# Will this change to a Trainium2 kernel pass its check?

The kernel runs 4 model parts in a row (lintf, samvit, mingru, tinystar) on the 8 cores of one Trainium2 chip. It is written with Tile and Bass and kept as a source tree under src/, which a build step joins into one file. The check builds it, runs it in the instruction-level simulator with the race detector on, and compares the outputs with a reference. The source before the change passes.

## The change

~~~diff
--- a/src/common/exchange.py
+++ b/src/common/exchange.py
@@ -28,8 +28,8 @@
     if last:
         trigger.wait_op(last[-1].sem, last[-1].count, "sem-ge")
     return _track(p, arrived, trigger.ins.remote_sem_inc(), dst, sent, pool.remote_dma_broadcast_local_sem_inc, src, ready)
-def gather(p, name, every, mine, ready, pattern="R p f -> S p R f"):
-    return _broadcast(p, name, every, mine, ready, repeat=pattern)
+def gather(p, name, every, mine, ready, pattern="R p f -> S p R f", **sizes):
+    return _broadcast(p, name, every, mine, ready, repeat=pattern, sizes=sizes or None)
 def scatter(p, name, out, mine, ready, pattern="R p S f -> S p R f", **sizes):
     return _broadcast(p, name, out, mine, ready, rearrange=pattern, sizes=sizes or None)
 def trigger(p):
--- a/src/common/slots.py
+++ b/src/common/slots.py
@@ -18,6 +18,8 @@
     return {n: p.nc.dram_tensor("gathered_" + n, list(s), BF16)[:, :] for n, s in OUTPUTS.items()}
 def by_rank(gathered):
     return gathered.rearrange("(r p) f -> r p f", r=8)
+def by_row(gathered):
+    return gathered.rearrange("(m r j) f -> m r j f", r=8, j=4)
 def by_fours(gathered):
     return gathered.rearrange("(m r j) f -> r m j f", r=8, j=4)
 
--- a/src/samvit/mlp.py
+++ b/src/samvit/mlp.py
@@ -53,7 +53,7 @@
     m = chain(p, out, steps, bank.free)
     bank.free = p.dve.after(m, xh).tensor_tensor(part, out, t("s.xh")[:, cols], ALU.add) if who == C.OWN else p.act.after(m).copy(part, out)
     return exchange.scatter(p, f"parts{c}{who}", t(f"s.parts{c}")[:, who, :], part, bank.free, "R (m S j) c -> S (R m j) c", m=4, j=4)
-def stage(p, heads):
+def stage(p, heads, release):
     t = p.t
     p.stream.unpark("m.vec", "t.vec")
     x1 = projected(p, heads)
@@ -61,10 +61,12 @@
     h2, xh = norm(p, x1)
     other = exchange.swap(p, "h2T", t("s.otherT"), t("s.h2T").rearrange("p k r -> p (k r)"), h2, xor=1)
     exchange.trigger(p)
+    release(other.ready)
     own = hidden_units(p, C.OWN, t("s.h2T"), h2, ORDER)
     first = [share(p, C.OWN, 0, own, xh)]
     others = hidden_units(p, C.OTHER, t("s.otherT").rearrange("p (k r) -> p k r", k=6), other.there)
+    first.append(share(p, C.OTHER, 0, others, xh))
+    last = [share(p, who, 1, hid, xh) for who, hid in ((C.OWN, own), (C.OTHER, others))]
     roots(p)
-    first.append(share(p, C.OTHER, 0, others, xh))
-    return first, [share(p, who, 1, hid, xh) for who, hid in ((C.OWN, own), (C.OTHER, others))]
+    return first, last
 
--- a/src/schedule.py
+++ b/src/schedule.py
@@ -58,18 +58,17 @@
             norm.roots(p)
             p.dve.after(states.here)
             rows = l_mlp.swap(p, 0, l_mlp.share(p, 0, side, parts[0]))
-            p.stream.through("s.up2", after=rows.ready)
+            p.stream.through("s.up0", after=rows.ready)
             rest = []
             qk = s_attend.stage(p, l_mlp.output(p, 0, rows), lambda: rest.append(l_mlp.share(p, 1, side, parts[1])))
             mT = s_scores.stage(p, qk)
             heads = exchange.swap(p, "heads", t("s.other"), t("s.mT").rearrange("p j r -> p (j r)"), mT)
             others = l_mlp.swap(p, 1, rest[0])
-            p.stream.through("t.kn0", after=heads.ready)
+            p.stream.through("s.down2", after=heads.ready)
             s_mlp.early(p, mT)
             p.dve.after(heads.here)
-            parts, tails = s_mlp.stage(p, heads)
+            parts, tails = s_mlp.stage(p, heads, lambda ready: p.stream.through("m.down", after=ready))
             p.stream.through("t.kn1", after=parts[1].ready)
-            t_keys.turn(p, range(0, 4), (6, 7, 4))
             ready = m_windows.ahead(p)
             piece = m_windows.stage(p, folds, ready, parts)
             p.act.engine.preload_act_table(FN.Silu)
@@ -82,30 +81,36 @@
             waves = (m_config.NEXT, m_config.LATER)
             for w in waves:
                 m_mlp.early(p, w, y1)
-            t_keys.turn(p, range(4, 8), (4, 5, 6))
+            t_keys.turn(p, range(0, 4), (4, 5, 6))
             warm.spin(p, 1, 2)
             g = m_scan.stage(p, pieces, ready)
             sent = [m_mlp.project(p, w, mark) for w, mark in zip(waves, g)]
             norm.roots(p)
             own = lambda rank: t("l.y")[:, 1 - rank // 4, :]
             exchange.to_first(p, "y0", [(slots.by_rank(p.gathered["y0"]), own)], y0)
-            t_keys.turn(p, range(8, 12), (4, 5, 1, 2))
+            t_keys.turn(p, range(4, 8), (4, 5, 1, 2))
+            warm.spin(p, 4, 2)
             sent = [m_mlp.norm(p, w, s) for w, s in zip(waves, sent)]
             p.act.engine.preload_act_table(FN.Silu)
+            warm.spin(p, 4, 4)
             shares = m_mlp.project_down(p, waves[0], m_mlp.hidden(p, waves[0], sent[0]), (p.act, p.dve))
-            p.stream.through("t.down", after=shares.ready)
+            p.stream.through("t.down", after=shares.here)
             hid = m_mlp.hidden(p, waves[1], sent[1])
             t_query.prepare(p, pieces.here)
             y2 = m_mlp.total(p, shares)
             rest = []
-            q, k, hT = t_query.stage(p, y2, lambda: rest.append(m_mlp.project_down(p, waves[1], hid, (p.act, p.act))))
-            outs = [(slots.by_fours(p.gathered[name]), lambda rank, name=name: t("m." + name)) for name in ("y1", "y2")]
-            mT = t_attend.stage(p, q, k, hT, lambda: exchange.to_first(p, "y1y2", outs, [y1, m_mlp.output(p, rest[0])]))
+            def behind_norm():
+                rest.append(m_mlp.project_down(p, waves[1], hid, (p.act, p.act)))
+                return t_keys.turn(p, range(8, 12), (5, 6), act=1)
+            q, k, hT = t_query.stage(p, y2, behind_norm)
+            exchange.to_first(p, "y1", [(slots.by_fours(p.gathered["y1"]), lambda rank: t("m.y1"))], y1)
             exchange.trigger(p)
+            mT = t_attend.stage(p, q, k, hT)
             h2 = t_mlp.project(p, mT)
             h2s = exchange.gather(p, "h2s", t("t.h2s"), t("t.h2T").rearrange("p k r -> p (k r)"), h2)
             for name in ("y1", "y2"):
                 p.foreign += [(m.sem, m.count, p.gathered[name]) for m in h2s.ready]
+            exchange.gather(p, "y2", slots.by_row(p.gathered["y2"]), t("m.y2"), m_mlp.output(p, rest[0]), "R (m j) f -> S m R j f", j=4)
             t_mlp.rows(p)
             warm.spin(p, 6, 2)
             part = t_mlp.stage(p, h2s)
--- a/src/tinystar/attend.py
+++ b/src/tinystar/attend.py
@@ -54,13 +54,12 @@
         d = p.dve.after(k).tensor_copy(t("t.mT")[64 * par : 64 * par + 64, :, :], by_seq[:, :, 6 * par : 6 * par + 6].rearrange("p b j -> p j b"))
     bank.free = d
     return d
-def stage(p, q, k, hT, gap):
+def stage(p, q, k, hT):
     groups = range(C.GROUPS)
     raw = [scores(p, g, q, k) for g in groups]
     tops = [highest(p, g, raw[g]) for g in groups]
     marks = [raised(p, g, tops[g]) for g in groups]
     v = new_rows(p, hT)
-    gap()
     by_keys = [weights(p, 0, marks[0])]
     for g in groups:
         if g < 2:
--- a/src/tinystar/keys.py
+++ b/src/tinystar/keys.py
@@ -1,6 +1,6 @@
 from src.common.turn import bf16
 def turn(p, seqs, banks, act=2):
-    t = p.t
+    t, marks = p.t, []
     ready = double(p, seqs)
     for n, b in enumerate(seqs):
         bank = p.bank[banks[n % len(banks)]]
@@ -11,6 +11,8 @@
             m = (lane if i == 2 else lane.quiet).transpose(dst[:, i * 128 : i * 128 + 128], src, t("ident"))
         out = t("t.kT")[:, b, :, :].rearrange("p i n -> p (i n)")
         bank.free = p.dve.after(m).tensor_copy(out, dst) if n % act else p.act.after(m).copy(out, dst)
+        marks.append(bank.free)
+    return marks
 def double(p, seqs):
     t, s = p.t, slice(seqs[0], seqs[-1] + 1)
     landed = p.stream.mark(*[f"t.kn{m}" for m in range(seqs[0] // 4, seqs[-1] // 4 + 1)])
--- a/src/tinystar/query.py
+++ b/src/tinystar/query.py
@@ -28,7 +28,7 @@
     x = t("m.yT")[:, :, 0:B]
     hT = norm(p, t("t.hT"), x, x, C.ORDER, C.GAIN_A, C.BIAS_A, y2)
     p.res = early(p, y2)
-    gap()
+    keys = gap()
     p.doubled = p.dve.after(p.stream.mark("t.wk")).tensor_copy(t("t.wk")[:, :, 1, :], t("t.wk")[:, :, 0, :])
     q, qb = None, p.bank[1]
     for j in range(6):
@@ -43,12 +43,12 @@
             dst, part = t("t.qq")[lo : lo + 64, :, first : first + 6], src[lo : lo + 64, :, :].rearrange("p k r -> p r k")
             marks.append(p.act.after(s, p.zeros).copy(dst, part) if src is swapped else p.dve.after(s, p.zeros).tensor_copy(dst, part))
     p.bank[0].free = marks
-    return marks, new_key(p, hT), hT
-def new_key(p, hT):
+    return marks, new_key(p, hT, keys), hT
+def new_key(p, hT, keys):
     t, kb = p.t, p.bank[2]
     wk = t("t.wk").rearrange("p k a e -> p k (a e)")
     k = chain(p, kb.ap[:, 0:B], cols_by(t("t.hT"), wk, tile(0)) + [bias_col(p, t("t.rows"), C.ROW_K, tile(0), B)], [hT, p.doubled, kb.free])
-    kb.free = p.act.after(k).copy(t("t.kT")[64:128, :, 2, 64], kb.ap[64:128, 0:B])
+    kb.free = p.act.after(k, keys).copy(t("t.kT")[64:128, :, 2, 64], kb.ap[64:128, 0:B])
     return kb.free
 def new_rows(p, hT):
     t, vb = p.t, p.bank[0]
~~~

## Review

The diff moves t_keys.turn batches later, drops one scratch bank list, changes stream.through marks and splits one y1y2 transfer in two. This read of src/schedule.py, the file with the largest hunks, asks what stands around those calls: which stages run between the turns, what is sent, and which marks each through names.

~~~text
$ cat -n src/schedule.py | sed -n '28,107p'
28	PLAN = [*consts.PLAN, *slots.PLAN, *l_plan.PLAN, *s_plan.PLAN, *m_plan.PLAN, *t_plan.PLAN]
29	def fill(p, core):
30	    s_small, s_weights = s_loads.batches(p, core)
31	    m_small, gates, m_weights = m_loads.batches(p)
32	    t_small, keys, values, t_first, t_late = t_loads.batches(p, core)
33	    for small in (s_small, m_small, t_small):
34	        p.stream.park(small)
35	    for batches in (s_weights, gates, m_weights, keys, t_first, values, t_late):
36	        p.stream.add(batches)
37	def run(tc, ins, outs):
38	    with ExitStack() as stack, tc.manual_schedule():
39	        p = Program(tc, ins, outs, PLAN, stack)
40	        t, nc = p.t, p.nc
41	        p.stream.add(l_loads.batches(p))
42	        side = nc.vector.snap(nc.vector.partition_id() // 4)
43	        p.gathered = slots.gathered(p)
44	        with p.section("stack"):
45	            p.stream.through("l.rows2")
46	            core = nc.sync.partition_id()
47	            fill(p, core)
48	            norm.roots(p)
49	            consts.make(p)
50	            nc.gpsimd.remote_dma_hostgen_rebase()
51	            k, mine = l_attend.stage(p)
52	            q, states = l_mix.summed(p, mine)
53	            s_attend.empty(p)
54	            folds = m_windows.prepare(p)
55	            p.stream.unpark("s.vec", "s.rows")
56	            p.stream.through("l.down1", after=states.ready)
57	            parts = l_mlp.stage(p, l_mix.stage(p, k, q, states), lambda: s_attend.ahead(p), lambda: s_attend.prepare(p))
58	            norm.roots(p)
59	            p.dve.after(states.here)
60	            rows = l_mlp.swap(p, 0, l_mlp.share(p, 0, side, parts[0]))
61	            p.stream.through("s.up2", after=rows.ready)
62	            rest = []
63	            qk = s_attend.stage(p, l_mlp.output(p, 0, rows), lambda: rest.append(l_mlp.share(p, 1, side, parts[1])))
64	            mT = s_scores.stage(p, qk)
65	            heads = exchange.swap(p, "heads", t("s.other"), t("s.mT").rearrange("p j r -> p (j r)"), mT)
66	            others = l_mlp.swap(p, 1, rest[0])
67	            p.stream.through("t.kn0", after=heads.ready)
68	            s_mlp.early(p, mT)
69	            p.dve.after(heads.here)
70	            parts, tails = s_mlp.stage(p, heads)
71	            p.stream.through("t.kn1", after=parts[1].ready)
72	            t_keys.turn(p, range(0, 4), (6, 7, 4))
73	            ready = m_windows.ahead(p)
74	            piece = m_windows.stage(p, folds, ready, parts)
75	            p.act.engine.preload_act_table(FN.Silu)
76	            pieces = exchange.gather(p, "pieces", t("m.pieces"), t("m.piece").rearrange("p k r -> p (k r)"), piece)
77	            p.stream.through("t.wq0", after=pieces.here)
78	            y0 = l_mlp.output(p, 1, others)
79	            y1 = m_windows.rows(p, tails)
80	            t_query.ahead(p)
81	            p.dve.after(p.stream.mark("t.vec")).tensor_scalar(t("t.eighth"), t("t.rows")[0:2, :], 0.125, None, ALU.mult)
82	            waves = (m_config.NEXT, m_config.LATER)
83	            for w in waves:
84	                m_mlp.early(p, w, y1)
85	            t_keys.turn(p, range(4, 8), (4, 5, 6))
86	            warm.spin(p, 1, 2)
87	            g = m_scan.stage(p, pieces, ready)
88	            sent = [m_mlp.project(p, w, mark) for w, mark in zip(waves, g)]
89	            norm.roots(p)
90	            own = lambda rank: t("l.y")[:, 1 - rank // 4, :]
91	            exchange.to_first(p, "y0", [(slots.by_rank(p.gathered["y0"]), own)], y0)
92	            t_keys.turn(p, range(8, 12), (4, 5, 1, 2))
93	            sent = [m_mlp.norm(p, w, s) for w, s in zip(waves, sent)]
94	            p.act.engine.preload_act_table(FN.Silu)
95	            shares = m_mlp.project_down(p, waves[0], m_mlp.hidden(p, waves[0], sent[0]), (p.act, p.dve))
96	            p.stream.through("t.down", after=shares.ready)
97	            hid = m_mlp.hidden(p, waves[1], sent[1])
98	            t_query.prepare(p, pieces.here)
99	            y2 = m_mlp.total(p, shares)
100	            rest = []
101	            q, k, hT = t_query.stage(p, y2, lambda: rest.append(m_mlp.project_down(p, waves[1], hid, (p.act, p.act))))
102	            outs = [(slots.by_fours(p.gathered[name]), lambda rank, name=name: t("m." + name)) for name in ("y1", "y2")]
103	            mT = t_attend.stage(p, q, k, hT, lambda: exchange.to_first(p, "y1y2", outs, [y1, m_mlp.output(p, rest[0])]))
104	            exchange.trigger(p)
105	            h2 = t_mlp.project(p, mT)
106	            h2s = exchange.gather(p, "h2s", t("t.h2s"), t("t.h2T").rearrange("p k r -> p (k r)"), h2)
107	            for name in ("y1", "y2"):
~~~

The lines show y1 and y2 leaving together in one to_first at line 103, before h2s at line 106; the diff sends y2 by gather after h2s while p.foreign at lines 107 and 108 still takes the marks of h2s. Reading src/common/exchange.py, which the diff edits: what does each transfer wait for, which semaphore does it raise, and what do ready, here and trigger mean?

~~~text
$ cat -n src/common/exchange.py | sed -n '1,80p'
1	from concourse.libnrt import CoreAddress, get_dma_mask_from_physical, logical_to_physical_core_id
2	from concourse.replica_groups import get_cc_xor_peer_info
3	from src.common.isa import GROUP
4	from src.common.lanes import Mark
5	CORES_PER_NODE = 128
6	TO_FIRST = 4 * 16 + 4 * 8
7	def engines(xor):
8	    return bin(get_cc_xor_peer_info(0, xor).peer_dma_mask).count("1")
9	class Sent:
10	    def __init__(self, here, there, ready):
11	        self.here, self.there, self.ready = here, there, ready
12	def _semaphores(p, name):
13	    return [p.tc.alloc_semaphore(f"{name}_{end}", fresh=True) for end in ("in", "out")]
14	def _track(p, arrived, n, dst, sent, m, src, ready):
15	    p.foreign += [(arrived, n, dst), (sent, m, src)]
16	    return Sent(Mark(sent, m), Mark(arrived, n), flat(ready))
17	def flat(marks):
18	    if isinstance(marks, (list, tuple)):
19	        return [m for part in marks for m in flat(part)]
20	    return [] if marks is None else [marks]
21	def _broadcast(p, name, dst, src, ready, **how):
22	    arrived, sent = _semaphores(p, name)
23	    pool, last = p.nc.gpsimd, flat(ready)
24	    p.pool.after(last[:-1])
25	    if not p.entered:
26	        how["bir_kernel_barrier"], p.entered = GROUP, True
27	    trigger = pool.remote_dma_broadcast_einops(dst, src, remote_sem=arrived, local_sem=sent, **how)
28	    if last:
29	        trigger.wait_op(last[-1].sem, last[-1].count, "sem-ge")
30	    return _track(p, arrived, trigger.ins.remote_sem_inc(), dst, sent, pool.remote_dma_broadcast_local_sem_inc, src, ready)
31	def gather(p, name, every, mine, ready, pattern="R p f -> S p R f"):
32	    return _broadcast(p, name, every, mine, ready, repeat=pattern)
33	def scatter(p, name, out, mine, ready, pattern="R p S f -> S p R f", **sizes):
34	    return _broadcast(p, name, out, mine, ready, rearrange=pattern, sizes=sizes or None)
35	def trigger(p):
36	    todo, p.put_off = p.put_off, []
37	    for arm in p.nc.gpsimd.switch_core_id(n=CORES_PER_NODE):
38	        for send in todo:
39	            send(arm)
40	def _wait(p, ready):
41	    for m in flat(ready):
42	        p.nc.gpsimd.wait_ge(m.sem, m.count)
43	def swap(p, name, theirs, mine, ready, xor=4):
44	    arrived, sent = _semaphores(p, name)
45	    def send(arm):
46	        peer = get_cc_xor_peer_info(arm.logical, xor)
47	        _wait(p, ready)
48	        p.nc.gpsimd.remote_dma(theirs, mine, remote_sem=arrived, local_sem=sent, pid=peer.peer_pid, routing_id=peer.peer_routing_id, dma_engine_mask=peer.peer_dma_mask)
49	    p.put_off.append(send)
50	    return _track(p, arrived, engines(xor), theirs, sent, engines(xor), mine, ready)
51	def share(p, name, slots, mine, ready):
52	    ends = [_semaphores(p, f"{name}{k}") for k in range(2)]
53	    sent = ends[0][1]
54	    def send(arm):
55	        peer, self_ = get_cc_xor_peer_info(arm.logical, 4), CoreAddress.from_physical(logical_to_physical_core_id(arm.logical))
56	        slot = 1 - arm.logical % 8 // 4
57	        _wait(p, ready)
58	        for pid, rid, mask in ((peer.peer_pid, peer.peer_routing_id, peer.peer_dma_mask), (self_.pnc, self_.rid, 0xFFFF & ~peer.peer_dma_mask)):
59	            p.nc.gpsimd.remote_dma(slots[slot], mine, remote_sem=ends[slot][0], local_sem=sent, pid=pid, routing_id=rid, dma_engine_mask=mask)
60	    p.put_off.append(send)
61	    n = engines(4)
62	    p.foreign += [(ends[k][0], n, slots[k]) for k in range(2)] + [(sent, 16, mine)]
63	    return [Mark(end[0], n) for end in ends], Mark(sent, 16)
64	def to_first(p, name, pieces, ready):
65	    arrived, sent = _semaphores(p, name)
66	    pool = p.nc.gpsimd
67	    def send(arm):
68	        rank = arm.logical % 8
69	        here, there = (logical_to_physical_core_id(k) for k in (arm.logical, arm.logical - rank))
70	        first, mask = CoreAddress.from_physical(there), get_dma_mask_from_physical(here, there)
71	        _wait(p, ready)
72	        for gathered, mine in pieces:
73	            pool.remote_dma(gathered[rank], mine(rank), remote_sem=arrived, local_sem=sent, pid=first.pnc, routing_id=first.rid, dma_engine_mask=mask)
74	        own = len(pieces) * bin(mask).count("1")
75	        if rank:
76	            pool.nop().then_inc(arrived, len(pieces) * TO_FIRST)
77	        if own < len(pieces) * 16:
78	            pool.nop().then_inc(sent, len(pieces) * 16 - own)
79	    p.put_off.append(send)
80	    for gathered, mine in pieces:
~~~

The lines show that Sent.ready holds the marks of the source data, here the local send count and there the arrivals; swap and to_first are put off until trigger, while gather runs at once on pool. Line 107 of src/schedule.py began the foreign entries for y1 and y2. Reading on there: who reads the gathered y1 and y2, and which arrivals does that reader wait for?

~~~text
$ cat -n src/schedule.py | sed -n '102,170p'
102	            outs = [(slots.by_fours(p.gathered[name]), lambda rank, name=name: t("m." + name)) for name in ("y1", "y2")]
103	            mT = t_attend.stage(p, q, k, hT, lambda: exchange.to_first(p, "y1y2", outs, [y1, m_mlp.output(p, rest[0])]))
104	            exchange.trigger(p)
105	            h2 = t_mlp.project(p, mT)
106	            h2s = exchange.gather(p, "h2s", t("t.h2s"), t("t.h2T").rearrange("p k r -> p (k r)"), h2)
107	            for name in ("y1", "y2"):
108	                p.foreign += [(m.sem, m.count, p.gathered[name]) for m in h2s.ready]
109	            t_mlp.rows(p)
110	            warm.spin(p, 6, 2)
111	            part = t_mlp.stage(p, h2s)
112	            shares = exchange.scatter(p, "shares", t("t.shares"), t("t.part"), part, "R p (S c) -> S p R c")
113	            exchange.gather(p, "all", t("t.all"), t("t.y"), t_total.stage(p, shares))
114	        with tc.If(core == 0):
115	            outputs.copy(p, p.outs[0], p.gathered["y0"], 8)
116	            outputs.copy(p, p.outs[1], p.gathered["y1"], 4)
117	            n = 8 * m_config.CRIT
118	            outputs.copy(p, p.outs[2][m_config.LENGTH - n :, :], p.gathered["y2"][:n, :], 3)
119	            outputs.copy(p, p.outs[2][: m_config.LENGTH - n, :], p.gathered["y2"][n:, :], 7)
120	        nc.scalar.dma_start(out=p.outs[3], in_=t("t.all").rearrange("p s c -> p (s c)"))
~~~

The diff's hunk for src/tinystar/keys.py makes turn return the marks of its copies; the hunk for src/schedule.py passes act=1 for the last batch. Reading that file as it stands before the change: which tiles does double write, which wait guards that write against earlier transposes, and what orders a copy into t.kT?

~~~text
$ cat -n src/tinystar/keys.py | sed -n '1,40p'
1	from src.common.turn import bf16
2	def turn(p, seqs, banks, act=2):
3	    t = p.t
4	    ready = double(p, seqs)
5	    for n, b in enumerate(seqs):
6	        bank = p.bank[banks[n % len(banks)]]
7	        dst = bf16(bank)[:, 0:384]
8	        for i in range(3):
9	            lane = p.pe.after(ready, p.stream.mark(f"t.kn{b // 4}"), bank.free)
10	            src = t("t.kn")[:, b, 2 * i : 2 * i + 2, :].rearrange("p j e -> p (j e)")
11	            m = (lane if i == 2 else lane.quiet).transpose(dst[:, i * 128 : i * 128 + 128], src, t("ident"))
12	        out = t("t.kT")[:, b, :, :].rearrange("p i n -> p (i n)")
13	        bank.free = p.dve.after(m).tensor_copy(out, dst) if n % act else p.act.after(m).copy(out, dst)
14	def double(p, seqs):
15	    t, s = p.t, slice(seqs[0], seqs[-1] + 1)
16	    landed = p.stream.mark(*[f"t.kn{m}" for m in range(seqs[0] // 4, seqs[-1] // 4 + 1)])
17	    return p.dve.after(landed).tensor_copy(t("t.kn")[64:128, s, 5, :], t("t.kn")[0:64, s, 5, :])
~~~

The diff's hunk for src/tinystar/query.py gives new_key the marks of the last turned keys and takes them from gap. Reading that file before the change: which banks do stage, new_key and new_rows use, what does gap stand between, and what ordered the new key column in t.kT after the copies of turn?

~~~text
$ cat -n src/tinystar/query.py | sed -n '1,62p'
1	from src.common.isa import ALU
2	from src.common.mm import bias_col, bias_row, chain, cols_by, rows_by
3	from src.common.norm import roots
4	from src.common.thin import layer_norm, over_rows, tile, view
5	from src.common.vectors import columns
6	from src.tinystar import config as C
7	from src.tinystar.residual import early
8	B = C.SEQS
9	def ahead(p):
10	    t, pool = p.t, p.pool
11	    m = columns(p, t("t.cols"), [(t("t.tall"), [tile(0)])], 3, p.stream.mark("t.vec"), p.act)
12	    bias = t("t.cols")[:, C.BIAS_Q : C.BIAS_Q + 6]
13	    p.bias_q = pool.after(m).tensor_scalar(bias, bias, C.SCALE, None, ALU.mult)
14	    pool.tensor_copy(t("t.swap")[:, 0:64], t("ident")[:, 64:128])
15	    pool.tensor_copy(t("t.swap")[:, 64:128], t("ident")[:, 0:64])
16	    p.voids = pool.memset(t("t.void"), C.VOID)
17	    p.prepared = pool.after(p.stream.mark("t.pick")).tensor_copy(t("t.sel"), t("t.pick"))
18	def prepare(p, free):
19	    pool, t = p.pool.after(free), p.t
20	    roots(p)
21	    p.zeros = pool.memset(t("t.qq"), 0.0)
22	def norm(p, out, x, xb, order, gain, bias, ready, x_ready=None):
23	    t, cols = p.t, p.t("t.cols")
24	    room = [t("t.c")[:, 0 : x.shape[1], :], t("t.sq")[:, 0 : x.shape[1], :], t("t.cg"), t("t.root")]
25	    return layer_norm(p, out, x, xb, order, cols[:, gain : gain + 6], cols[:, bias : bias + 6], room, C.EPS, p.bank[0], ready, x_ready)
26	def stage(p, y2, gap):
27	    t, cols = p.t, p.t("t.cols")
28	    x = t("m.yT")[:, :, 0:B]
29	    hT = norm(p, t("t.hT"), x, x, C.ORDER, C.GAIN_A, C.BIAS_A, y2)
30	    p.res = early(p, y2)
31	    gap()
32	    p.doubled = p.dve.after(p.stream.mark("t.wk")).tensor_copy(t("t.wk")[:, :, 1, :], t("t.wk")[:, :, 0, :])
33	    q, qb = None, p.bank[1]
34	    for j in range(6):
35	        q = chain(p, qb.ap[:, j * B : j * B + B], cols_by(t("t.hT"), t("t.wq"), tile(j)), [hT, p.stream.mark("t.wq0", "t.wq1"), qb.free])
36	    q = p.dve.after(q, p.bias_q).scalar_tensor_tensor(t("t.qT"), view(qb, 6, B), C.SCALE, over_rows(cols[:, C.BIAS_Q : C.BIAS_Q + 6], B), ALU.mult, ALU.add)
37	    qb.free = q
38	    s = chain(p, p.bank[0].ap[:, 0 : 6 * B], [(t("t.swap"), t("t.qT").rearrange("p k r -> p (k r)"))], [q, p.prepared, p.bank[0].free])
39	    swapped = view(p.bank[0], 6, B)
40	    marks = []
41	    for lo, even, odd in ((0, t("t.qT"), swapped), (64, swapped, t("t.qT"))):
42	        for first, src in ((0, even), (6, odd)):
43	            dst, part = t("t.qq")[lo : lo + 64, :, first : first + 6], src[lo : lo + 64, :, :].rearrange("p k r -> p r k")
44	            marks.append(p.act.after(s, p.zeros).copy(dst, part) if src is swapped else p.dve.after(s, p.zeros).tensor_copy(dst, part))
45	    p.bank[0].free = marks
46	    return marks, new_key(p, hT), hT
47	def new_key(p, hT):
48	    t, kb = p.t, p.bank[2]
49	    wk = t("t.wk").rearrange("p k a e -> p k (a e)")
50	    k = chain(p, kb.ap[:, 0:B], cols_by(t("t.hT"), wk, tile(0)) + [bias_col(p, t("t.rows"), C.ROW_K, tile(0), B)], [hT, p.doubled, kb.free])
51	    kb.free = p.act.after(k).copy(t("t.kT")[64:128, :, 2, 64], kb.ap[64:128, 0:B])
52	    return kb.free
53	def new_rows(p, hT):
54	    t, vb = p.t, p.bank[0]
55	    steps = rows_by(t("t.hT"), t("t.wv"), slice(0, 64)) + [bias_row(p, t("t.rows"), C.ROW_V, slice(0, 64), B)]
56	    v = chain(p, vb.ap[:B, 0:64], steps, [hT, vb.free, p.stream.mark("t.wv")])
57	    vb.free = p.dve.after(v).tensor_copy(t("t.vnew"), vb.ap[:B, 0:64])
58	    return vb.free
59	def new_values(p, v):
60	    t, marks = p.t, []
61	    for bank, seqs in ((0, range(0, 8)), (1, range(8, B))):
62	        for b in seqs:
~~~

Lines 116 to 119 copy gathered y1 and y2 after the section, but the wait itself was not shown. turn reads t.kn and writes t.kT after double; new_key overwrites one t.kT column. Hazards named: t.kn bytes reused before the later turn, bank reuse under warm.spin, and y2 landing late. Where are t.kn, t.kT, t.down, m.y2 and foreign placed or used?

~~~text
$ grep -rnE '["( ](t\.kn|t\.kT|t\.down|m\.y2|t\.void)|foreign|def spin|\.kn\{|"(kn|kT|y2|down)"|over=|["'"'"']t\.k' src
src/tinystar/query.py:16:    p.voids = pool.memset(t("t.void"), C.VOID)
src/tinystar/query.py:51:    kb.free = p.act.after(k).copy(t("t.kT")[64:128, :, 2, 64], kb.ap[64:128, 0:B])
src/tinystar/mlp.py:33:        steps = [(t("t.hid")[:, j, :], t("t.down")[:, j, C.COLS[c]], hid[j], p.stream.mark("t.down")) for j in range(3)]
src/tinystar/plan.py:15:        ("t.void", (1, 63), BF16),
src/tinystar/plan.py:18:        ("t.kn", (128, 12, 6, 64), BF16),
src/tinystar/plan.py:21:    *pack("w4", 18432, ("s_mlp", A), [("t.kT", (128, 12, 3, 128), BF16)]),
src/tinystar/plan.py:30:        ("t.down", (128, 3, 768), BF16),
src/tinystar/loads.py:40:        *cache(p, core, "k", t("t.kn")),
src/tinystar/loads.py:45:        *[deep("wo", "w_o", k, k + 2, f"wo{k // 2}") for k in (0, 2, 4)], deep("up", "w_up", 0, 6), Batch("t.down", [(t("t.down"), plain(i("w_down")))])]
src/tinystar/attend.py:14:            lane.quiet.matmul(pair[out, half, 0:384], t("t.qq")[lo : lo + 64, b, :], t("t.kT")[lo : lo + 64, b, :, :].rearrange("p i n -> p (i n)"), start=True, stop=True)
src/tinystar/attend.py:16:    return p.pe.after(p.voids).matmul(pair[:, 1, ODD:384], ones, t("t.void"), start=False, stop=True, skip_group_check=True)
src/tinystar/keys.py:9:            lane = p.pe.after(ready, p.stream.mark(f"t.kn{b // 4}"), bank.free)
src/tinystar/keys.py:10:            src = t("t.kn")[:, b, 2 * i : 2 * i + 2, :].rearrange("p j e -> p (j e)")
src/tinystar/keys.py:12:        out = t("t.kT")[:, b, :, :].rearrange("p i n -> p (i n)")
src/tinystar/keys.py:16:    landed = p.stream.mark(*[f"t.kn{m}" for m in range(seqs[0] // 4, seqs[-1] // 4 + 1)])
src/tinystar/keys.py:17:    return p.dve.after(landed).tensor_copy(t("t.kn")[64:128, s, 5, :], t("t.kn")[0:64, s, 5, :])
src/schedule.py:67:            p.stream.through("t.kn0", after=heads.ready)
src/schedule.py:71:            p.stream.through("t.kn1", after=parts[1].ready)
src/schedule.py:96:            p.stream.through("t.down", after=shares.ready)
src/schedule.py:102:            outs = [(slots.by_fours(p.gathered[name]), lambda rank, name=name: t("m." + name)) for name in ("y1", "y2")]
src/schedule.py:107:            for name in ("y1", "y2"):
src/schedule.py:108:                p.foreign += [(m.sem, m.count, p.gathered[name]) for m in h2s.ready]
src/schedule.py:118:            outputs.copy(p, p.outs[2][m_config.LENGTH - n :, :], p.gathered["y2"][:n, :], 3)
src/schedule.py:119:            outputs.copy(p, p.outs[2][: m_config.LENGTH - n, :], p.gathered["y2"][n:, :], 7)
src/common/slots.py:16:OUTPUTS = {"y0": (1024, 512), "y1": (512, 768), "y2": (320, 512)}
src/common/warm.py:1:def spin(p, bank, count, after=None):
src/common/exchange.py:15:    p.foreign += [(arrived, n, dst), (sent, m, src)]
src/common/exchange.py:62:    p.foreign += [(ends[k][0], n, slots[k]) for k in range(2)] + [(sent, 16, mine)]
src/common/exchange.py:81:        p.foreign += [(arrived, len(pieces) * TO_FIRST, gathered), (sent, len(pieces) * 16, mine(0))]
src/common/program.py:34:            self.foreign, self.put_off = [], []
src/common/program.py:38:            for sem, count, ap in self.foreign:
src/mingru/mlp.py:72:    bank.free = p.dve.after(m).tensor_copy(t("m.y2"), bf16(bank, C.ROWS)[:, 0:512])
src/mingru/plan.py:57:        ("m.y2", (40, 512), BF16),
~~~

The grep placed t.kn at src/tinystar/plan.py line 18 and t.kT at line 21 in pack w4, and p.foreign is walked at src/common/program.py line 38. Reading src/tinystar/plan.py from line 1: which tiles share bytes with t.kn and t.kT, and what comes after them in those bytes?

~~~text
$ cat -n src/tinystar/plan.py | sed -n '1,60p'
1	from src.common.arena import pack
2	from src.common.isa import BF16, F32
3	FIRST, A, M, S = "l_attend", "t_attend", "t_mlp", "t_sum"
4	PLAN = [
5	    *pack("const", 4608, ("s_attend", S), [
6	        ("t.cols", (128, 40), F32),
7	        ("t.tall", (39, 128), BF16),
8	        ("t.sel", (12, 96), BF16),
9	        ("t.swap", (128, 128), BF16),
10	    ]),
11	    *pack("const", 15616, (FIRST, S), [
12	        ("t.rows", (4, 768), BF16),
13	        ("t.eighth", (2, 768), BF16),
14	        ("t.pick", (12, 96), F32),
15	        ("t.void", (1, 63), BF16),
16	    ]),
17	    *pack("w4", 0, (FIRST, A), [
18	        ("t.kn", (128, 12, 6, 64), BF16),
19	        ("t.vn", (128, 12, 6, 64), BF16),
20	    ]),
21	    *pack("w4", 18432, ("s_mlp", A), [("t.kT", (128, 12, 3, 128), BF16)]),
22	    *pack("w1", 36864, ("m_scan", A), [
23	        ("t.wq", (128, 6, 768), BF16),
24	        ("t.wk", (128, 6, 2, 64), BF16),
25	        ("t.wv", (128, 6, 64), BF16),
26	    ]),
27	    *pack("w2", 20480, ("m_scan", S), [
28	        ("t.wo", (128, 6, 768), BF16),
29	        ("t.up", (128, 6, 384), BF16),
30	        ("t.down", (128, 3, 768), BF16),
31	    ]),
32	    *pack("act", 2048, (A, S), [
33	        ("t.c", (128, 6, 12), F32),
34	        ("t.sq", (128, 6, 12), BF16),
35	        ("t.cg", (128, 6, 12), F32),
36	        ("t.root", (128, 12), F32),
37	        ("t.hT", (128, 6, 12), BF16),
38	        ("t.xb", (128, 6, 12), BF16),
39	        ("t.qT", (128, 6, 12), BF16),
40	        ("t.vnew", (12, 64), BF16),
41	        ("t.top", (128, 3), F32),
42	        ("t.tot", (128, 3), F32),
43	        ("t.inv", (128, 3), F32),
44	        ("t.mT", (128, 6, 12), BF16),
45	        ("t.h2T", (128, 6, 12), BF16),
46	    ]),
47	    *pack("act", 4096, (A, S), [
48	        ("t.qq", (128, 12, 32), BF16),
49	        ("t.mix", (128, 3, 64), BF16),
50	        ("t.x1", (12, 768), BF16),
51	        ("t.hid", (128, 3, 96), BF16),
52	        ("t.res", (128, 6, 12), F32),
53	    ]),
54	    *pack("w2", 0, (A, S), [
55	        ("t.pr", (128, 3, 2, 384), BF16),
56	        ("t.prT", (128, 3, 6, 128), BF16),
57	    ]),
58	    *pack("w2", 9216, (M, S), [
59	        ("t.part", (96, 768), BF16),
60	        ("t.y", (96, 96), BF16),
~~~

The grep showed m.y2 written at src/mingru/mlp.py line 72 as a bfloat copy out of a bank, and project_down of both waves lives in that file. Reading src/mingru/mlp.py: which banks and tiles do project_down, total and output use, and what does output wait for?

~~~text
$ cat -n src/mingru/mlp.py | sed -n '16,78p'
16	    for h, (b, lane) in enumerate(zip(w.shares, lanes)):
17	        bank = p.bank[b]
18	        for i in range(2):
19	            m = chain(p, bank.ap[:, i * n : (i + 1) * n], steps(2 * h + i), [ready, bank.free])
20	        dst, src = out[:, :, 2 * h : 2 * h + 2, :].rearrange("p s k r -> p k s r"), bank.ap[:, 0 : 2 * n].rearrange("p (k s r) -> p k s r", k=2, s=8)
21	        bank.free = lane.after(m).copy(dst, src) if lane is p.act else lane.after(m).tensor_copy(dst, src)
22	        marks.append(bank.free)
23	    return exchange.scatter(p, f"m_{name}{w.tag}", t(f"m.{name}i{w.tag}"), out.rearrange("p s k r -> p (s k r)"), marks, "R p (S c) -> S p R c")
24	def project(p, w, g):
25	    t = p.t
26	    steps = lambda k: [(t("m.wo")[:, tile(k)], t("m.g" + w.tag).rearrange("p s r -> p (s r)"), p.stream.mark("m.wo"))]
27	    return shares(p, w, "o", steps, g, (p.act, p.dve))
28	def added(p, w, name, sent, bank, onto):
29	    t, out = p.t, bank.ap[:, 0 : 4 * w.rows]
30	    for r in range(8):
31	        lane = p.pe.after(sent.there, None if onto else bank.free)
32	        m = (lane if r == 7 else lane.quiet).matmul(out, t("ident"), t(f"m.{name}i{w.tag}")[:, r, :], start=r == 0 and not onto, stop=r == 7, skip_group_check=True)
33	    return m
34	def norm(p, w, sent):
35	    t, bank = p.t, p.bank[w.residual]
36	    x1, own = view(bank, 4, w.rows), t("m.h2" + w.tag)
37	    m = added(p, w, "o", sent, bank, onto=True)
38	    sq = p.act.after(m).activation(t("m.sq" + w.tag), x1, FN.Square)
39	    gain = t("m.cols")[:, C.GAIN_M : C.GAIN_M + 4]
40	    h2 = rms_norm(p, own, x1, t("m.sq" + w.tag), gain, (t("m.xg" + w.tag), t("m.root" + w.tag)), C.EPS, p.bank[w.sums], sq)
41	    sent = exchange.gather(p, "m_h2" + w.tag, t("m.hi" + w.tag), own.rearrange("p k r -> p (k r)"), h2)
42	    if w is C.LATER:
43	        bank.free = p.x1 = p.dve.after(m).tensor_copy(t("m.x1" + w.tag), x1)
44	    return sent
45	def hidden(p, w, sent):
46	    t, n = p.t, 8 * w.rows
47	    x, sg, hid = t("m.hi" + w.tag).rearrange("p s (k r) -> p k s r", k=4), t("m.sg" + w.tag), t("m.hid" + w.tag).rearrange("p t r -> p (t r)")
48	    gb, ub = (p.bank[b] for b in w.hidden)
49	    for bank, name in ((gb, "m.gate"), (ub, "m.up")):
50	        for i in range(2):
51	            steps = [(t(name)[:, k, C.UNITS * i : C.UNITS * i + C.UNITS], x[:, k, :, :]) for k in range(4)]
52	            m = chain(p, bank.ap[: C.UNITS, i * n : (i + 1) * n], steps, [sent.there, p.stream.mark(name), bank.free])
53	        if bank is gb:
54	            gb.free = g = p.act.after(m).activation(sg, gb.ap[: C.UNITS, 0 : 2 * n], FN.Silu)
55	    ub.free = p.dve.after(m, g).tensor_tensor(hid, ub.ap[: C.UNITS, 0 : 2 * n], sg, ALU.mult)
56	    return ub.free
57	def project_down(p, w, hid, lanes):
58	    t = p.t
59	    steps = lambda k: [(t("m.down")[:, i, tile(k)], t("m.hid" + w.tag)[:, i, :], p.stream.mark("m.down")) for i in range(2)]
60	    return shares(p, w, "d", steps, hid, lanes)
61	def total(p, sent):
62	    w = C.NEXT
63	    bank = p.bank[w.residual]
64	    m = added(p, w, "d", sent, bank, onto=True)
65	    bank.free = p.dve.after(m).tensor_copy(p.t("m.yT")[:, :, 0 : w.rows], view(bank, 4, w.rows))
66	    return bank.free
67	def output(p, sent):
68	    t, w, bank = p.t, C.LATER, p.bank[1]
69	    m = added(p, w, "d", sent, bank, onto=False)
70	    m = bank.free = p.dve.after(m, p.x1).tensor_tensor(t("m.yT")[:, :, w.first :], view(bank, 4, w.rows), t("m.x1" + w.tag), ALU.add)
71	    m = rows_again(p, bank, t("m.yT"), m)
72	    bank.free = p.dve.after(m).tensor_copy(t("m.y2"), bf16(bank, C.ROWS)[:, 0:512])
73	    return bank.free
~~~

The grep showed p.foreign set at line 34 and walked at line 38 of src/common/program.py. Reading that file: what does the walk do with each semaphore, count and access pattern, how does p.act.after or a bank hold marks, and what do the y1 and y2 entries at src/schedule.py line 108 add?

~~~text
$ cat -n src/common/program.py | sed -n '1,70p'
1	from contextlib import contextmanager
2	from src.common.arena import Arena
3	from src.common.lanes import EPOCH, Lane
4	from src.common.stream import Stream
5	class Bank:
6	    def __init__(self, ap):
7	        self.ap, self.free = ap, None
8	class Program:
9	    def __init__(self, tc, ins, outs, plan, stack):
10	        self.tc, self.nc = tc, tc.nc
11	        nc = tc.nc
12	        self.ins = {k: v[tuple(slice(None) for _ in v.shape)] for k, v in ins.items()}
13	        self.outs = [v[:, :] for v in outs]
14	        engines = dict(pe=nc.tensor, act=nc.scalar, dve=nc.vector, pool=nc.gpsimd)
15	        self.lanes = {k: Lane(k, e, tc.alloc_semaphore("lane_" + k)) for k, e in engines.items()}
16	        self.pe, self.act, self.dve, self.pool = (self.lanes[k] for k in engines)
17	        self.arena = Arena(tc, plan, stack)
18	        self.pairs = self.arena.pairs
19	        self.bank = [Bank(self.pairs[i // 2][:, i % 2, :]) for i in range(8)]
20	        self.stream = Stream(self)
21	        self.entered = False
22	    def t(self, name):
23	        return self.arena.ap(name)
24	    @contextmanager
25	    def section(self, name):
26	        done = {}
27	        EPOCH[0] += 1
28	        with self.tc.tile_critical(name=name, done=done):
29	            for lane in self.lanes.values():
30	                lane.begin()
31	            for bank in self.bank:
32	                bank.free = None
33	            self.stream.begin()
34	            self.foreign, self.put_off = [], []
35	            yield
36	            assert not self.put_off, f"{name}: sends without their trigger()"
37	            self.stream.finish(done)
38	            for sem, count, ap in self.foreign:
39	                done.setdefault((sem, count), []).append(whole(ap))
40	            for lane in self.lanes.values():
41	                assert lane.covered, f"{name}: the last instructions of {lane.name} raise nothing"
42	                if lane.count:
43	                    done.setdefault((lane.sem, lane.count), []).extend(whole(a) for a in lane.touched.values())
44	def whole(ap):
45	    t = ap.tensor
46	    return t[tuple(slice(None) for _ in t.shape)]
~~~

The walk adds every foreign count to the section's done map; output uses bank 1 after the m.di tile of LATER arrives; packs show t.kn and t.kT live to t_attend. Hazard left: banks 5 and 6 in behind_norm and bank 1 in the later output, against accumulations held in src/tinystar. From the lines of early, scores and project: which banks do they hold, and with which free marks?

~~~text
$ grep -rnE 'bank\[|pairs|\.free|def (early|project|rows|stage|scores|new_values|raised|weights|highest)|p\.res' src/tinystar
src/tinystar/query.py:25:    return layer_norm(p, out, x, xb, order, cols[:, gain : gain + 6], cols[:, bias : bias + 6], room, C.EPS, p.bank[0], ready, x_ready)
src/tinystar/query.py:26:def stage(p, y2, gap):
src/tinystar/query.py:30:    p.res = early(p, y2)
src/tinystar/query.py:33:    q, qb = None, p.bank[1]
src/tinystar/query.py:35:        q = chain(p, qb.ap[:, j * B : j * B + B], cols_by(t("t.hT"), t("t.wq"), tile(j)), [hT, p.stream.mark("t.wq0", "t.wq1"), qb.free])
src/tinystar/query.py:37:    qb.free = q
src/tinystar/query.py:38:    s = chain(p, p.bank[0].ap[:, 0 : 6 * B], [(t("t.swap"), t("t.qT").rearrange("p k r -> p (k r)"))], [q, p.prepared, p.bank[0].free])
src/tinystar/query.py:39:    swapped = view(p.bank[0], 6, B)
src/tinystar/query.py:45:    p.bank[0].free = marks
src/tinystar/query.py:48:    t, kb = p.t, p.bank[2]
src/tinystar/query.py:50:    k = chain(p, kb.ap[:, 0:B], cols_by(t("t.hT"), wk, tile(0)) + [bias_col(p, t("t.rows"), C.ROW_K, tile(0), B)], [hT, p.doubled, kb.free])
src/tinystar/query.py:51:    kb.free = p.act.after(k).copy(t("t.kT")[64:128, :, 2, 64], kb.ap[64:128, 0:B])
src/tinystar/query.py:52:    return kb.free
src/tinystar/query.py:54:    t, vb = p.t, p.bank[0]
src/tinystar/query.py:56:    v = chain(p, vb.ap[:B, 0:64], steps, [hT, vb.free, p.stream.mark("t.wv")])
src/tinystar/query.py:57:    vb.free = p.dve.after(v).tensor_copy(t("t.vnew"), vb.ap[:B, 0:64])
src/tinystar/query.py:58:    return vb.free
src/tinystar/query.py:59:def new_values(p, v):
src/tinystar/query.py:63:            lane = p.pe.after(v, p.bank[bank].free)
src/tinystar/query.py:64:            out = p.bank[bank].ap[64:65, (b % 8) * 64 : (b % 8) * 64 + 64]
src/tinystar/query.py:70:    src = p.bank[bank].ap[64:65, 0 : 64 * len(seqs)].rearrange("p (b e) -> p b e", e=64)
src/tinystar/query.py:72:    p.bank[bank].free = p.act.after(m, p.stream.mark("t.vn0", "t.vn1", "t.vn2")).copy(dst, src)
src/tinystar/query.py:73:    return p.bank[bank].free
src/tinystar/total.py:3:def stage(p, shares):
src/tinystar/total.py:4:    t, n, bank = p.t, C.TOTAL, p.bank[0]
src/tinystar/total.py:6:    m = chain(p, out, [(t("ident")[:n, :n], t("t.shares")[:, r, :]) for r in range(8)], [shares.there, bank.free])
src/tinystar/mlp.py:10:def project(p, mT):
src/tinystar/mlp.py:11:    t, bank = p.t, p.bank[TURNED]
src/tinystar/mlp.py:14:    xb = p.dve.after(m, p.res).tensor_tensor(t("t.xb"), product, t("t.res"), ALU.add)
src/tinystar/mlp.py:15:    bank.free = p.dve.tensor_tensor(t("t.cg"), product, t("t.res"), ALU.add)
src/tinystar/mlp.py:16:    h2 = norm(p, t("t.h2T"), t("t.cg"), t("t.xb"), range(6), C.GAIN_M, C.BIAS_M, xb, bank.free)
src/tinystar/mlp.py:19:def rows(p):
src/tinystar/mlp.py:20:    t, bank = p.t, p.bank[2]
src/tinystar/mlp.py:22:    bank.free = x1 = p.act.after(m).copy(t("t.x1"), bf16(bank, B)[:, 0:768])
src/tinystar/mlp.py:26:        chain(p, out, steps, p.bank[4 + c].free, part="first")
src/tinystar/mlp.py:27:def stage(p, h2s):
src/tinystar/attend.py:7:def scores(p, g, q, k):
src/tinystar/attend.py:8:    t, pair = p.t, p.pairs[1 + g]
src/tinystar/attend.py:13:            lane = p.pe.after(q, k, p.bank[2 + 2 * g].free, p.bank[3 + 2 * g].free)
src/tinystar/attend.py:17:def highest(p, g, m):
(62 lines in all)
~~~

Scores wait for the free marks of banks 2 to 7, the lines of t_mlp set bank marks, and t.res is a tile, so bank holds look guarded; the 62-line list was cut. src/tinystar/plan.py and src/mingru/plan.py place tiles by pack. Asked here: which packs hold m.y2, m.yT, m.x1 and m.di, until when, and does spin wait for its bank?

~~~text
$ grep -rnE '^ +\*?pack\("(act|w[0-9])", .*\b(M|S|A|"t_[a-z]+")\)|^ +\*?\[?\(f?"m\.(y|x1|di|down)|in range\(count|after, .*bank|bank\]\.free, after|(A, M|FIRST|LAST).* = "' src
src/tinystar/plan.py:3:FIRST, A, M, S = "l_attend", "t_attend", "t_mlp", "t_sum"
src/tinystar/plan.py:17:    *pack("w4", 0, (FIRST, A), [
src/tinystar/plan.py:21:    *pack("w4", 18432, ("s_mlp", A), [("t.kT", (128, 12, 3, 128), BF16)]),
src/tinystar/plan.py:22:    *pack("w1", 36864, ("m_scan", A), [
src/tinystar/plan.py:27:    *pack("w2", 20480, ("m_scan", S), [
src/tinystar/plan.py:32:    *pack("act", 2048, (A, S), [
src/tinystar/plan.py:47:    *pack("act", 4096, (A, S), [
src/tinystar/plan.py:54:    *pack("w2", 0, (A, S), [
src/tinystar/plan.py:58:    *pack("w2", 9216, (M, S), [
src/samvit/plan.py:3:FIRST, A, M = "l_attend", "s_attend", "s_mlp"
src/samvit/plan.py:13:    *pack("w2", 0, (FIRST, M), [
src/samvit/plan.py:22:    *pack("w4", 18432, (FIRST, A), [("s.hank", (128, 6, 224), BF16)]),
src/samvit/plan.py:23:    *pack("act", 0, (A, M), [
src/samvit/plan.py:27:    *pack("act", 4096, (A, M), [
src/samvit/plan.py:36:    *pack("act", 11392, (A, A), [
src/samvit/plan.py:40:    *pack("act", 11392, (M, M), [
src/common/warm.py:5:    for i in range(count):
src/common/warm.py:6:        lane = p.pe.after(after, p.bank[bank].free)
src/common/consts.py:4:FIRST, LAST = "l_attend", "t_sum"
src/mingru/plan.py:3:FIRST, A, G, M, T = "l_attend", "m_scan", "m_gates", "m_mlp", "t_attend"
src/mingru/plan.py:15:    *pack("w3", 0, (FIRST, M), [
src/mingru/plan.py:22:        ("m.down", (96, 2, 512), BF16),
src/mingru/plan.py:30:        ("m.di" + tag, (128, 8, 4 * n), BF16),
src/mingru/plan.py:34:        ("m.x1" + tag, (128, 4, n), F32),
src/mingru/plan.py:39:    *pack("act", 2048, (A, M), [
src/mingru/plan.py:46:    *pack("act", 5120, (A, M), [
src/mingru/plan.py:56:        ("m.yT", (128, 4, 40), BF16),
src/mingru/plan.py:57:        ("m.y2", (40, 512), BF16),
src/lintf/plan.py:3:A, M, SAMVIT, LAST = "l_attend", "l_mlp", "s_mlp", "m_mlp"
src/lintf/plan.py:13:    *pack("w1", 0, (A, M), [
src/lintf/plan.py:23:    *pack("w1", 36864, (A, M), [("l.x1z", (128, 2, 512), F32)]),
src/lintf/plan.py:24:    *pack("act", 0, (A, M), [
~~~

spin waits for its bank's free mark at src/common/warm.py line 6, so bank 4 is guarded. The grep showed m.x1, m.di, m.yT and m.y2 in src/mingru/plan.py, and T there means t_attend, but not each pack's end. Reading that file: do those tiles outlive t_attend, now that output runs after the h2s gather, and in which pack do they lie?

~~~text
$ cat -n src/mingru/plan.py | sed -n '1,62p'
1	from src.common.arena import pack
2	from src.common.isa import BF16, F32
3	FIRST, A, G, M, T = "l_attend", "m_scan", "m_gates", "m_mlp", "t_attend"
4	PLAN = [
5	    *pack("const", 1024, ("s_attend", M), [
6	        ("m.tall", (6, 128), BF16),
7	        ("m.wide", (1, 512), BF16),
8	        ("m.rows", (1, 512), BF16),
9	        ("m.cols", (128, 15), F32),
10	    ]),
11	    *pack("const", 22016, (FIRST, M), [
12	        ("m.fold", (128, 2, 64), BF16),
13	        ("m.order", (64, 40), BF16),
14	    ]),
15	    *pack("w3", 0, (FIRST, M), [
16	        ("m.wy", (128, 4, 128), BF16),
17	        ("m.wu", (128, 4, 128), BF16),
18	        ("m.wf", (128, 4, 128), BF16),
19	        ("m.wo", (128, 512), BF16),
20	        ("m.gate", (128, 4, 192), BF16),
21	        ("m.up", (128, 4, 192), BF16),
22	        ("m.down", (96, 2, 512), BF16),
23	    ]),
24	    *pack("w1", 0, (A, T), [x for tag, n in (("c", 12), ("r", 28)) for x in (
25	        ("m.o" + tag, (128, 8, 4, n), BF16),
26	        ("m.oi" + tag, (128, 8, 4 * n), BF16),
27	        ("m.h2" + tag, (128, 4, n), BF16),
28	        ("m.hi" + tag, (128, 8, 4 * n), BF16),
29	        ("m.d" + tag, (128, 8, 4, n), BF16),
30	        ("m.di" + tag, (128, 8, 4 * n), BF16),
31	        ("m.sq" + tag, (128, 4, n), BF16),
32	        ("m.xg" + tag, (128, 4, n), F32),
33	        ("m.root" + tag, (128, n), F32),
34	        ("m.x1" + tag, (128, 4, n), F32),
35	        ("m.sg" + tag, (96, 16 * n), F32),
36	        ("m.hid" + tag, (96, 2, 8 * n), BF16),
37	    )]),
38	    *pack("act", 0, (A, T), [("m.y1", (64, 768), BF16)]),
39	    *pack("act", 2048, (A, M), [
40	        ("m.xq", (128, 4, 40), BF16),
41	        ("m.sq", (128, 4, 40), BF16),
42	        ("m.xg", (128, 4, 40), F32),
43	        ("m.root", (128, 40), F32),
44	        ("m.piece", (128, 4, 40), BF16),
45	    ]),
46	    *pack("act", 5120, (A, M), [
47	        ("m.th", (128, 320), F32),
48	        ("m.keep", (128, 320), F32),
49	        ("m.feed", (128, 320), F32),
50	        ("m.trail", (128, 320), F32),
51	        ("m.side", (128, 320), F32),
52	        ("m.gc", (128, 8, 12), BF16),
53	        ("m.gr", (128, 8, 28), BF16),
54	    ]),
55	    *pack("act", 12288, (A, T), [
56	        ("m.yT", (128, 4, 40), BF16),
57	        ("m.y2", (40, 512), BF16),
58	    ]),
59	]
~~~

The lines answer the question: m.di and m.x1 lie in w1 and m.yT and m.y2 at act 12288, all planned to t_attend only, yet the pack starts listed for act and w1 show none starting later than t_attend. Left unread: the DRAM target of the y2 gather in the library and the samvit load order. Does the check pass?

## Verdict

1. The change turns keys 8 to 11 inside t_query.stage, sends y2 by gather after h2s, and releases loads later.
2. New key column: turn (keys.py:12-13) writes all of t.kT for each sequence; query.py:51 overwrites one column. Formerly turn was emitted well before. With act=1 the last copies run on act, gap returns their marks, and new_key waits for them. Earlier dve copies precede p.doubled, which the key chain awaits (query.py:32, 50). Closed. Scores wait for q and k (attend.py:13).
3. Banks 5 and 6: turn waits for bank.free (keys.py:9), as do scores (attend.py:13) and spin (warm.py:6). The NEXT accumulation ends in total (mingru/mlp.py:65), before the late turn. Closed.
4. Bytes: t.kn and t.kT are planned through t_attend (tinystar/plan.py:17-21). The late output reads m.di, m.x1 and m.yT, planned to t_attend (mingru/plan.py:24-58). The pack starting at t_mlp is w2 9216 (plan.py:58); the act packs at 2048 and 4096 start at t_attend. Likely no overlap.
5. y2 arrival: _track puts its count in p.foreign (exchange.py:15), which program.py:38-39 adds to the section's end. Closed for the wait.
6. Open: DRAM as the broadcast's target, the pattern with j=4, and the order of samvit batches under the new through calls. This weighs most; likely sound, since scatter already uses sizes and the loads only move later.

Forecast: passes.

## The check

~~~text
tile_stack_lintf_samvit_mingru_tinystar.py: 46 modules, 1823 lines
Relative error of output 0 in the simulator: 3.418e-03
Relative error of output 1 in the simulator: 4.332e-03
Relative error of output 2 in the simulator: 5.383e-03
Relative error of output 3 in the simulator: 6.364e-03
1 passed
~~~

## What the pass rests on

The check passed, with output errors from 3.4e-03 to 6.4e-03. The wait on keys in new_key is the guard that the change adds, yet both copies run on act, and src/common/exchange.py imports Mark from src.common.lanes. Reading src/common/lanes.py: does after emit a wait for a mark of the same lane, or drop it as ordered by the engine?

~~~text
$ cat -n src/common/lanes.py | sed -n '1,75p'
1	EPOCH = [0]
2	class Mark:
3	    def __init__(self, sem, count):
4	        self.sem, self.count, self.epoch = sem, count, EPOCH[0]
5	class Quiet:
6	    def __init__(self, lane):
7	        self.lane = lane
8	    def __getattr__(self, op):
9	        return lambda *args, **how: self.lane.issue(op, False, args, how)
10	class Lane:
11	    def __init__(self, name, engine, sem):
12	        self.name, self.engine, self.sem = name, engine, sem
13	        self.quiet = Quiet(self)
14	        self.begin()
15	    def begin(self):
16	        self.count, self.covered, self.seen, self.touched = 0, True, {}, {}
17	    def after(self, *marks):
18	        for m in marks:
19	            if isinstance(m, (list, tuple)):
20	                self.after(*m)
21	            elif m is not None and m.epoch == EPOCH[0] and self.seen.get(id(m.sem), 0) < m.count:
22	                self.engine.wait_ge(m.sem, m.count)
23	                self.seen[id(m.sem)] = m.count
24	        return self
25	    def issue(self, op, marked, args, how):
26	        for a in (*args, *how.values()):
27	            tensor = getattr(a, "tensor", None)
28	            if tensor is not None and tensor.name not in self.touched:
29	                self.touched[tensor.name] = a
30	        inst = getattr(self.engine, op)(*args, **how)
31	        self.covered = marked
32	        if not marked:
33	            return None
34	        inst.then_inc(self.sem, 1)
35	        self.count += 1
36	        return Mark(self.sem, self.count)
37	    def __getattr__(self, op):
38	        return lambda *args, **how: self.issue(op, True, args, how)
~~~

Lane.after does emit wait_ge for a mark of its own lane (lines 21 to 23), so the keys wait is a real instruction on act. Whether it is needed depends on overlap of two writes on one engine. Asked of the docs: does the race detector order two accesses of the same engine by program order, or demand a semaphore?

~~~text
$ grep -rnE '[Ss]ame[- ]engine|same queue|RaceCondition|race detector|write-after-write|WAW|in flight on' docs
(library or docs, not printed)
~~~

The grep pointed to the vector engine page, lines 325 to 354, and line 203 of the Bass page says that waits on the same engine are often required, with deep pipelines as the reason. Reading docs/trainium-docs/engines/02-vector-engine.md there: does the overlap rule cover a write after a write, and does it speak of act?

~~~text
$ cat -n docs/trainium-docs/engines/02-vector-engine.md | sed -n '322,360p'
(library or docs, not printed)
~~~

The lines read there did not settle a write after a write on act. Grepping the library: what does its race detector say of accesses of one engine with no wait between them, and are both writes reported when only program order stands between them?

~~~text
$ grep -rnE '[Ss]ame[- ]engine|RaceCondition|in[- ]order (retire|complet)|write-write|write/write|WriteAfterWrite|waw' lib/concourse
(library or docs, not printed)
~~~

The grep pointed to RaceCondition at lib/concourse/race_detector.pyi line 41 but did not show how two unwaited writes of one engine are judged. keys is the wait that the change adds, and the last two act copies reach new_key through no other wait that was read. Does the changed kernel fail once new_key no longer waits for keys?

new_key overwrites one column of t.kT per sequence in partitions 64 to 127. It is emitted after turn, now inside behind_norm, has filled t.kT for sequences 8 to 11 by copies on act, with the query chain and the copies into t.qq (query.py:32-45) in between. The wait on keys makes act see those copies finished before the overwrite starts. Without it the copies of sequences 10 and 11 reach the overwrite by the program order of act. The kernel should likely fail with a RaceCondition between two writes on act to t.kT; if the detector takes writes of one engine as ordered, it passes.

~~~diff
--- a/src/tinystar/query.py
+++ b/src/tinystar/query.py
@@ -48,7 +48,7 @@
     t, kb = p.t, p.bank[2]
     wk = t("t.wk").rearrange("p k a e -> p k (a e)")
     k = chain(p, kb.ap[:, 0:B], cols_by(t("t.hT"), wk, tile(0)) + [bias_col(p, t("t.rows"), C.ROW_K, tile(0), B)], [hT, p.doubled, kb.free])
-    kb.free = p.act.after(k, keys).copy(t("t.kT")[64:128, :, 2, 64], kb.ap[64:128, 0:B])
+    kb.free = p.act.after(k).copy(t("t.kT")[64:128, :, 2, 64], kb.ap[64:128, 0:B])
     return kb.free
 def new_rows(p, hT):
     t, vb = p.t, p.bank[0]
~~~

The run likely stops with a RaceCondition on t.kT, naming two writes on act: the copy in turn for sequence 10 or 11 and the copy in new_key. Build and semaphores should be unaffected.

~~~text
tile_stack_lintf_samvit_mingru_tinystar.py: 46 modules, 1823 lines
E   concourse.bass_interp.WorkerRaceCondition: Worker process crashed during simulation: 1 (exit code 1), 2 (exit code 1), 3 (exit code 1), 4 (exit code 1), 5 (exit code 1), 6 (exit code 1), 7 (exit code 1), 8 (exit code 1)
E   Worker 1 raised bass_rust.RaceCondition: Single-core race (core 0)
E   WRITE(timed_kernel/t.kT_3533) without proper synchronization with prior op WRITE(timed_kernel/t.kT_3533) which is Activation instruction #122, but this WRITE is only synchronized with Activation instructions through #121.
E   Prior Instruction I-3931 : ACT TensorCopy wait:S[lane_pe]>=130 out=[dt.bfloat16@timed_kernel/t.kT_3533_set+3840:[[4608, 128], [1, 384]]] in=[dt.bfloat16@pair2_set+1024:[[2048, 128], [1, 384]]]  update:S[lane_act]++1 layer=timed_kernel
E   Current Instruction I-4001 : ACT TensorCopy wait:S[lane_pe]>=139 out=[dt.bfloat16@timed_kernel/t.kT_3533_set+295232:[[4608, 64], [384, 12]]] in=[dt.float32@pair1_set+65536:[[1024, 64], [1, 12]]]  update:S[lane_act]++1 layer=timed_kernel
E   Prior WRITE AP: PhysicalAccessPattern(ap=[[4608, 128], [1, 384]], offset=3840, dtype=dt.bfloat16, dynamic_ap_info=None, memref='timed_kernel/t.kT_3533', memsetref='timed_kernel/t.kT_3533_set', shape_register=None, bass_ap=None)
E   Current WRITE AP: PhysicalAccessPattern(ap=[[4608, 64], [384, 12]], offset=295232, dtype=dt.bfloat16, dynamic_ap_info=None, memref='timed_kernel/t.kT_3533', memsetref='timed_kernel/t.kT_3533_set', shape_register=None, bass_ap=None)
E   Shadow view of prior WRITE:1222
E   Shadow view of current WRITE:1284
E   Prior Instruction Traceback:
E     File "test_sim_stack_lintf_samvit_mingru_tinystar.py", line 1161, in test_tile_stack_lintf_samvit_mingru_tinystar
E       _rtest()
E     File "test_sim_stack_lintf_samvit_mingru_tinystar.py", line 867, in test_tile_stack_lintf_samvit_mingru_tinystar
E       _ret = tile_stack_lintf_samvit_mingru_tinystar_kernel(tc, ins, outs)
E     File "src/main.py:17, in tile_stack_lintf_samvit_mingru_tinystar_kernel
E       schedule__run(tc, ins, outs)
E     File "src/schedule.py:105, in schedule__run
E       q, k, hT = tinystar_query__stage(p, y2, behind_norm)
E     File "src/tinystar/query.py:31, in tinystar_query__stage
E       keys = gap()
E     File "src/schedule.py:104, in behind_norm
E       return tinystar_keys__turn(p, range(8, 12), (5, 6), act=1)
E     File "src/tinystar/keys.py:13, in tinystar_keys__turn
E       bank.free = p.dve.after(m).tensor_copy(out, dst) if n % act else p.act.after(m).copy(out, dst)
E     File "src/common/lanes.py:38, in <lambda>
E       return lambda *args, **how: self.issue(op, True, args, how)
E     File "src/common/lanes.py:30, in issue
E       inst = getattr(self.engine, op)(*args, **how)
E   Current Instruction Traceback:
E     File "test_sim_stack_lintf_samvit_mingru_tinystar.py", line 1161, in test_tile_stack_lintf_samvit_mingru_tinystar
E       _rtest()
E     File "test_sim_stack_lintf_samvit_mingru_tinystar.py", line 867, in test_tile_stack_lintf_samvit_mingru_tinystar
E       _ret = tile_stack_lintf_samvit_mingru_tinystar_kernel(tc, ins, outs)
E     File "src/main.py:17, in tile_stack_lintf_samvit_mingru_tinystar_kernel
E       schedule__run(tc, ins, outs)
E     File "src/schedule.py:105, in schedule__run
E       q, k, hT = tinystar_query__stage(p, y2, behind_norm)
E     File "src/tinystar/query.py:46, in tinystar_query__stage
E       return marks, tinystar_query__new_key(p, hT, keys), hT
E     File "src/tinystar/query.py:51, in tinystar_query__new_key
...
E     File "src/common/lanes.py:30, in issue
E       inst = getattr(self.engine, op)(*args, **how)
E   caused by RuntimeError: in instruction I-4001: OpDebugInfo(OpDebugInfoData { op_name: None, tensorizer_id: None, filename: Some("tile_stack_lintf_samvit_mingru_tinystar.py"), lineno: Some(94), bass_funcname: Some("common_lanes__Lane.issue"), kernel_name: Some("test_tile_stack_lintf_samvit_mingru_tinystar:timed_kernel"), 
E   (The other workers' errors are in this exception's `raised`, and on stderr.)
1 failed
~~~

## Why

In the changed kernel, `behind_norm` fills `t.kT` for sequences 8 to 11 by copies on act, and `new_key` in `src/tinystar/query.py` then overwrites one column per sequence, also on act, after waiting for `keys`, the marks that `turn` returns. With that wait removed, the run stopped with a RaceCondition: the overwrite was synchronized with act only through #121, while the prior write, #122, was the copy at offset 3840, sequence 10 at 384 elements each. The runs do not isolate the y2 gather, the bank choices or the changed load releases.

To carry away: `new_key`'s overwrite of `t.kT` passed without a `keys` wait when the last `turn` stood before `t_query.stage` and alternated act and dve, passed with that `turn` in `behind_norm`, all on act, and the wait, and failed there without it.

Read before the verdict: src/schedule.py:28-107, src/common/exchange.py:1-80, src/schedule.py:102-170, src/tinystar/keys.py:1-40, src/tinystar/query.py:1-62, src/tinystar/plan.py:1-60, src/mingru/mlp.py:16-78, src/common/program.py:1-70, src/mingru/plan.py:1-62.
